# Will this change to a Trainium2 kernel pass its check?

The kernel runs 3 model parts in a row (beit, dsv2, gptneo) on the 8 cores of one Trainium2 chip. It is written with Tile and Bass and kept as a source tree under src/, which a build step joins into one file. The check builds it, runs it in the instruction-level simulator with the race detector on, and compares the outputs with a reference. The source before the change passes.

## The change

~~~diff
--- a/src/beit/attention.py
+++ b/src/beit/attention.py
@@ -4,7 +4,7 @@
 from src.common.gemm import chain
 from src.common.rows import evacuate
 from src.common.section import Section
-from src.common.types import ALU, BF
+from src.common.types import ALU, BF, CORES
 def load_bias(k, b):
     table = k.ins["beit_pos_bias"]
     for h in range(HEADS):
@@ -48,30 +48,42 @@
         h, i = units[u]
         dst = pT[h][:, :, i * 128:(i + 1) * 128]
         done["e", u] = s.on(engine, [turns[u % 2], pT[h]], lambda: evacuate(getattr(nc, engine), dst, turns[u % 2][:], nc), tickets(("T", u)))
-    def product(h):
-        last = [("e", h * TILES + i) for i in range(TILES)]
-        done["O", h] = s.pe([outs[h], b.v, pT[h]], lambda: chain(nc, outs[h][:], [(b.v[:, r, h, :], pT[h][:, r, :]) for r in range(TILES)]), tickets(*last))
-    def divide(h):
+    def product(u):
+        h, i = units[u]
+        cols = slice(i * 128, (i + 1) * 128)
+        done["O", u] = s.pe([outs[h], b.v, pT[h]], lambda: chain(nc, outs[h][:, cols], [(b.v[:, r, h, :], pT[h][:, r, cols]) for r in range(TILES)]), tickets(("e", u)))
+    def divide(h, first, last):
         mine, sums = slice(h * HEAD, (h + 1) * HEAD), slice((1 - h) * HEAD, (2 - h) * HEAD)
-        inverse = softmax.invert(k, s, total[mine, :], total, outs[h][sums, :], outs[h], tickets(("O", h)))
-        for cols, n, at in ((slice(0, FRONT), OWN_FRONT, 0), (slice(FRONT, None), OWN - OWN_FRONT, OWN_FRONT)):
-            view = lambda t, cols=cols, n=n: t[mine, cols].rearrange("p (s i) -> p s i", i=n)
-            s.dve([outs[h], total, b.mix], lambda v=view, a=at, c=n: nc.vector.tensor_tensor(b.mix[mine, :, a:a + c], v(outs[h]), v(total), ALU.mult), [inverse])
-    for step in ((score, 0), (score, 1), (score, 2), (bias, 0), (exp, 0), (bias, 1), (exp, 1), (score, 3), (bias, 2)):
-        step[0](step[1])
+        cols = slice(first * 128, last * 128)
+        inverse = softmax.invert(k, s, total[mine, cols], total, outs[h][sums, cols], outs[h], tickets(("O", h * TILES + last - 1)))
+        if first == 0:
+            move(h, mine, slice(0, FRONT), OWN_FRONT, slice(0, OWN_FRONT), slice(0, CORES), inverse)
+        for lo, hi in pieces(first, last):
+            n = OWN - OWN_FRONT
+            move(h, mine, slice(FRONT + lo * n, FRONT + hi * n), n, slice(OWN_FRONT, OWN), slice(lo, hi), inverse)
+    def move(h, mine, cols, n, at, cores, inverse):
+        view = lambda t: t[mine, cols].rearrange("p (s i) -> p s i", i=n)
+        s.dve([outs[h], total, b.mix], lambda: nc.vector.tensor_tensor(b.mix[mine, cores, at], view(outs[h]), view(total), ALU.mult), [inverse])
+    for u in range(3):
+        score(u)
+        bias(u)
+        exp(u)
+    score(3)
     for u in range(len(units)):
         turn(u)
         if u + 4 < len(units):
             score(u + 4)
-        if u + 2 < len(units):
-            exp(u + 2)
         if u + 3 < len(units):
             bias(u + 3)
-        out(u, "vector" if u % 2 else "scalar")
-        if u == TILES:
-            product(0)
-            divide(0)
-    product(1)
-    divide(1)
+            exp(u + 3)
+        if u > 0:
+            product(u - 1)
+        out(u, "scalar" if u in (3, 6) else "vector")
+    product(len(units) - 1)
+    divide(0, 0, TILES)
+    divide(1, 0, TILES)
     s.run()
+def pieces(first, last):
+    n = OWN - OWN_FRONT
+    return [(-(-(max(first * 128, FRONT) - FRONT) // n), (last * 128 - FRONT) // n)]
 
--- a/src/beit/prologue.py
+++ b/src/beit/prologue.py
@@ -1,5 +1,7 @@
 import concourse.bass as bass
+from src.beit import weights
 from src.beit.config import EPS, FRONT, J, OWN, OWN_FRONT, TILES
+from src.common.gemm import idle
 from src.common.norms import row_stats, rsqrt
 from src.common.rows import evacuate
 from src.common.types import ALU, BF, F32
@@ -10,28 +12,41 @@
     x, eng, rest = k.ins["beit_x"], k.nc.gpsimd, OWN - OWN_FRONT
     eng.dma_start(b.xo[0:OWN_FRONT, :], x[bass.ds(me * OWN_FRONT, OWN_FRONT), :])
     eng.dma_start(b.xo[OWN_FRONT:OWN, :], x[bass.ds(me * rest + FRONT, rest), :])
-def norm(k, b):
+def run(k, b):
+    bank = k.arena.ps("stat", [128, 512])
+    idle(k, bank, b.x[0][:, 0:512], 12)
+    weights.bias(k, b)
+    mv = k.arena.small("mv", [128, TILES, 2], F32)
+    rstd = k.arena.small("rstd1", [128, TILES], F32)
+    def stats(i):
+        row_stats(k, b.x[i], mv[:, i, :], k.arena.small("stats", [128, 2, 6], F32, bufs=2))
+    def scale(i):
+        rsqrt(k, rstd[:, i:i + 2], mv[:, i:i + 2, 1], EPS)
+    def apply(i):
+        k.nc.vector.tensor_scalar(b.hn[i][:], b.x[i][:], mv[:, i, 0:1], rstd[:, i:i + 1], ALU.subtract, ALU.mult)
+    stats(0)
+    stats(1)
+    scale(0)
+    stats(2)
+    apply(0)
+    apply(1)
+    stats(3)
+    scale(2)
+    weights.add_bias(k, b)
+    apply(2)
+    apply(3)
+    weights.gains(k, b)
+    for i in range(TILES):
+        turn(k, b, i)
+        if i == 1:
+            idle(k, bank, b.hn[0][:, 0:512], 4)
+def turn(k, b, i):
     nc = k.nc
-    for pair in range(TILES // 2):
-        mv = k.arena.small("mv", [128, 2, 2], F32, bufs=2)
-        rstd = k.arena.small("rstd1", [128, 2], F32, bufs=2)
-        for i in range(2):
-            stats = k.arena.small("stats", [128, 2, 6], F32, bufs=2)
-            row_stats(k, b.x[2 * pair + i], mv[:, i, :], stats)
-        rsqrt(k, rstd[:], mv[:, :, 1], EPS)
-        for i in range(2):
-            n = 2 * pair + i
-            normed = nc.vector.tensor_scalar(b.hn[n][:], b.x[n][:], mv[:, i, 0:1], rstd[:, i:i + 1], ALU.subtract, ALU.mult)
-    k.order.mark("beit rows", normed)
-def turn(k, b):
-    nc, ident = k.nc, k.consts.ident
-    for i in range(TILES):
-        ps = k.arena.ps("tr", [128, J, 128], BF)
-        cols = b.hn[i][:].rearrange("t (p j) -> t j p", j=J)
-        for j in range(J):
-            nc.tensor.transpose(ps[:, j, :], cols[:, j, :], ident[:])
-        out = b.hT[:, :, i * 128:(i + 1) * 128]
-        evacuate(nc.scalar if i % 2 else nc.vector, out, ps[:], nc)
+    ps = k.arena.ps("tr", [128, J, 128], BF)
+    cols = b.hn[i][:].rearrange("t (p j) -> t j p", j=J)
+    for j in range(J):
+        nc.tensor.transpose(ps[:, j, :], cols[:, j, :], k.consts.ident[:])
+    evacuate(nc.scalar if i % 2 else nc.vector, b.hT[:, :, i * 128:(i + 1) * 128], ps[:], nc)
 def turn_own(k, b):
     nc, ident = k.nc, k.consts.ident
     ps = k.arena.ps("tr", [128, J, OWN], BF)
--- a/src/beit/weights.py
+++ b/src/beit/weights.py
@@ -24,16 +24,17 @@
         (b.wup, [(b.wup[:], i["beit_w_up"][:, :].rearrange("(p j) n -> p j n", j=J))]),
         (b.wdown, [(b.wdown[:], i["beit_w_down"][:, :].rearrange("(p m) n -> p m n", m=M))]),
     ])
-def fold(k, b):
+def bias(k, b):
+    bias = vec(b, "b_a")
+    b.bias_ps, b.row_ps = k.arena.ps("mix", [128, 2]), k.arena.ps("gemm", [1, 128])
+    for w in range(2):
+        chain(k.nc, b.bias_ps[:, w:w + 1], [(b.wqkv[:, w, j, :], bias[:, j:j + 1]) for j in range(J)])
+    chain(k.nc, b.row_ps[:], [(bias[:, j:j + 1], b.wqkv[:, 2, j, :]) for j in range(J)])
+def add_bias(k, b):
+    k.nc.vector.tensor_tensor(b.beff[:, 0:2], b.bias_ps[:], b.cols[:, 0:2], ALU.add)
+    k.nc.vector.tensor_tensor(b.v_row[:], b.row_ps[:], b.bv_row[:], ALU.add)
+def gains(k, b):
     nc = k.nc
-    ps = k.arena.ps("stat", [128, 2])
-    row = k.arena.ps("mix", [1, 128])
-    bias = vec(b, "b_a")
-    for w in range(2):
-        chain(nc, ps[:, w:w + 1], [(b.wqkv[:, w, j, :], bias[:, j:j + 1]) for j in range(J)])
-    chain(nc, row[:], [(bias[:, j:j + 1], b.wqkv[:, 2, j, :]) for j in range(J)])
-    nc.vector.tensor_tensor(b.beff[:, 0:2], ps[:], b.cols[:, 0:2], ALU.add)
-    nc.vector.tensor_tensor(b.v_row[:], row[:], b.bv_row[:], ALU.add)
     nc.scalar.copy(b.gain[:], vec(b, "g_a"))
     slices = b.wqkv[:].rearrange("p w j n -> p j w n")
     fold_gain(k, nc.scalar, slices[:, 0:J // 2], b.gain[:, 0:J // 2], J // 2)
--- a/src/common/gemm.py
+++ b/src/common/gemm.py
@@ -4,12 +4,12 @@
         inst = nc.tensor.matmul(out, lhsT, rhs, start=first and i == 0, stop=last and i == end)
     return inst
 def warm(k, section, bank, rhs, tile, count):
-    def emit():
-        for _ in range(count):
-            inst = k.nc.tensor.matmul(bank[:, 0:rhs.shape[1]], k.consts.ident[:], rhs, start=True, stop=True)
-        return inst
     if count:
-        section.pe([bank, tile, k.consts.ident], emit)
+        section.pe([bank, tile, k.consts.ident], lambda: idle(k, bank, rhs, count))
+def idle(k, bank, rhs, count):
+    for _ in range(count):
+        inst = k.nc.tensor.matmul(bank[:, 0:rhs.shape[1]], k.consts.ident[:], rhs, start=True, stop=True)
+    return inst
 def fold_ranks(nc, out, ident, slots):
     chain(nc, out, [(ident, s) for s in slots])
 
--- a/src/dsv2/close.py
+++ b/src/dsv2/close.py
@@ -1,7 +1,7 @@
-from src.dsv2.config import J, OWN, T
+from src.dsv2.config import J, OWN
 from src.common.gemm import fold_ranks
 from src.common.rows import to_rows
-from src.common.types import ALU, BF, CORES
+from src.common.types import ALU, CORES
 def reduce(k, d, h):
     nc = k.nc
     js = slice(h * J, (h + 1) * J)
@@ -10,9 +10,9 @@
     nc.vector.tensor_tensor(d.y1T[h][:], ps[:], d.x3[:, js, :], ALU.add)
 def rows(k, d, h):
     to_rows(k, d.y1n[h], d.y1T[h], "tr", [k.nc.vector, k.nc.scalar])
-def landing(k, h):
-    return k.nc.dram_tensor(f"y1_rows{h}", [T, J * 128], BF)
-def store(k, d, h, box, rows):
-    box.gather(d.y1n[h][:], "R t d -> S (R t) d")
-    k.nc.sync.dma_start(k.outs[1][:, h * J * 128:(h + 1) * J * 128], rows[:, :])
+def send(d, h, box):
+    box.gather(d.y1n[h][:], "R t d -> S t R d")
+def store(k, d, h):
+    cols = slice(h * J * 128, (h + 1) * J * 128)
+    k.nc.sync.dma_start(k.outs[1][:, cols].rearrange("(r t) d -> t r d", t=OWN), d.rowsR[h][:])
 
--- a/src/dsv2/plan.py
+++ b/src/dsv2/plan.py
@@ -95,4 +95,5 @@
         sb = self.sb
         self.y1T = [sb("act", 27 * KB + 768 * h, [P, J, OWN], BF, f"y1T{h}") for h in range(HALVES)]
         self.y1n = [sb("act", 2 * KB * h, [OWN, J * P], BF, f"y1n{h}") for h in range(HALVES)]
+        self.rowsR = [sb("w_moe", 16 * KB * (h + 1), [OWN, CORES, J * P], BF, f"rowsR{h}") for h in range(HALVES)]
 
--- a/src/schedule.py
+++ b/src/schedule.py
@@ -35,7 +35,7 @@
         begin(k, b, d, g)
         beit(k, b, d)
         dsv2(k, d, b, g)
-        gptneo(k, g, d)
+        tail(k, d, g)
 def begin(k, b, d, g):
     b.weights()
     b.entry()
@@ -60,25 +60,23 @@
     dsv2_weights.second(k, d)
 def beit(k, b, d):
     with k.exchange.open(b.mixR[:]) as (mix,):
-        beit_prologue.turn_own(k, b)
-        beit_merge.prepare(k, b)
-        beit_prologue.norm(k, b)
-        beit_prologue.turn(k, b)
-        beit_weights.fold(k, b)
+        beit_prologue.run(k, b)
         beit_qkv.run(k, b)
         dsv2_fold.natural(k, d)
         beit_attention.run(k, b)
         beit_merge.send(b, mix)
     b.middle()
     with k.exchange.open(*(t[:] for t in b.h2R)) as h2:
+        beit_prologue.turn_own(k, b)
+        beit_merge.prepare(k, b)
         beit_weights.fold_up(k, b)
-        dsv2_fold.tables(k, d)
         beit_merge.run(k, b)
         beit_ffn.norm(k, b, h2)
     beit_close.prepare(k, b)
     b.ffn()
     with k.exchange.open(*(t[:] for t in b.partR)) as part:
         dsv2_weights.gate(k, d, after="beit h1")
+        dsv2_fold.tables(k, d)
         dsv2_fold.weights(k, d)
         beit_ffn.up(k, b)
         beit_ffn.down(k, b, part)
@@ -107,9 +105,6 @@
         dsv2_merge.reduce(k, d)
         dsv2_moe_norm.run(k, d, h3)
     behind_moe(k, d, b, g)
-    with k.exchange.open(*(t[:] for t in (*d.lastR, *d.part7R))) as boxes:
-        dsv2_moe_up.run(k, d)
-        dsv2_moe_down.run(k, d, boxes[:2], boxes[2:])
 def behind_moe(k, d, b, g):
     d.down_weights()
     g.weights()
@@ -123,26 +118,29 @@
     with k.exchange.open(d.xlR[:], rows[:, :, :]) as (xl, y0):
         dsv2_moe_norm.share_last(k, d, xl)
         beit_close.store(k, b, y0, rows)
-def gptneo(k, g, d):
-    gptneo_keys.turn(k, g)
+def tail(k, d, g):
     d.close()
     g.entry()
     g.heads()
     g.close()
-    rows = [dsv2_close.landing(k, h) for h in range(2)]
-    with k.exchange.open(*(r[:, :] for r in rows), g.partR[:]) as (y1a, y1b, y2):
+    with k.exchange.open(*(t[:] for t in (*d.lastR, *d.part7R, *d.rowsR, g.partR))) as (l0, l1, p0, p1, y1a, y1b, y2):
+        dsv2_moe_up.run(k, d)
+        dsv2_moe_down.run(k, d, (l0, l1), (p0, p1))
+        gptneo_keys.turn(k, g)
         dsv2_close.reduce(k, d, 0)
         dsv2_close.rows(k, d, 0)
-        dsv2_close.store(k, d, 0, y1a, rows[0])
+        dsv2_close.send(d, 0, y1a)
         gptneo_enter.run(k, g, d.lastR, d.xlR[:, 7])
+        dsv2_close.store(k, d, 0)
         gptneo_close.prepare(k, g)
         gptneo_qkv.run(k, g)
-        dsv2_close.reduce(k, d, 1)
         gptneo_attention.scores(k, g)
         gptneo_attention.soft(k, g)
+        dsv2_close.reduce(k, d, 1)
         gptneo_attention.mix(k, g)
         gptneo_close.project(k, g, y2)
         dsv2_close.rows(k, d, 1)
-        dsv2_close.store(k, d, 1, y1b, rows[1])
+        dsv2_close.send(d, 1, y1b)
         gptneo_close.store(k, g)
+        dsv2_close.store(k, d, 1)
 
~~~

## Review

The diff adds rowsR in src/dsv2/plan.py at 16 KB times (h + 1) of the "w_moe" region, and lets a remote gather write it while the mixture-of-experts weights may still be in use. This look asks which tiles that plan places in "w_moe", at what offsets, and in which phase each is created.

~~~text
$ cat -n src/dsv2/plan.py | sed -n '1,80p'
1	from src.dsv2.config import EXPERT, HALVES, HEADS, HTILES, J, L, LAST, N, NOPE, OWN, QDIM, SHARED, T, TILES, VDIM
2	from src.common.types import BF, CORES, F32, P
3	KB = 1024
4	class Plan:
5	    def __init__(self, k):
6	        self.sb, self.small = k.arena.sb, k.arena.small
7	    def tables(self):
8	        sb = self.sb
9	        self.gains = self.small("gains", [P, 2, HALVES, J], BF)
10	        self.g_c = self.small("g_c", [P, L], BF)
11	        self.cos = self.small("cosT", [P, T], BF)
12	        self.sin = self.small("sinT", [P, T], BF)
13	        self.own_cos = sb("w_eff", 15 * KB, [P, OWN], BF, "own_cos")
14	        self.own_sin = sb("w_eff", 15 * KB + 128, [P, OWN], BF, "own_sin")
15	        self.staged = sb("w_moe", 0, [P, 2, TILES + 1, 32], BF, "staged")
16	    def natural(self):
17	        return self.sb("w_moe", KB, [P, 2, P], BF, "natural", bufs=4)
18	    def raw(self):
19	        sb = self.sb
20	        self.wq_raw = sb("w_raw", 0, [P, HALVES, J, HEADS * QDIM], BF, "wq_raw")
21	        self.wkv_raw = sb("w_raw", 12 * KB, [P, HALVES, J, L * P + 64], BF, "wkv_raw")
22	    def attention_weights(self):
23	        sb = self.sb
24	        self.wq = sb("w_eff", 0, [P, J, HEADS * QDIM], BF, "wq")
25	        self.wkv = sb("w_eff", 6 * KB, [P, J, L * P + 64], BF, "wkv")
26	        self.wlift = sb("w_att", 0, [P, L, HEADS * (NOPE + VDIM)], BF, "wlift")
27	        self.wo2 = sb("w_att", 4 * KB, [P, HEADS, N * P], BF, "wo2")
28	    def moe_weights(self):
29	        sb = self.sb
30	        self.wg = sb("w_moe", 0, [P, HALVES, J, EXPERT], BF, "wg")
31	        self.wu = sb("w_moe", 22 * KB, [P, HALVES, J, EXPERT], BF, "wu")
32	        self.wsg = sb("w_moe", 44 * KB, [P, HALVES, J, SHARED], BF, "wsg")
33	        self.wsu = sb("w_moe", 49 * KB + 512, [P, HALVES, J, SHARED], BF, "wsu")
34	    def down_weights(self):
35	        self.wd = self.sb("w_raw", 0, [P, HTILES, N * P], BF, "wd")
36	    def entry(self):
37	        sb = self.sb
38	        self.sq2 = sb("act", 24 * KB, [P, J, OWN], BF, "sq2")
39	        self.rstd2 = sb("act", 26 * KB, [P, OWN], F32, "rstd2")
40	        self.n = sb("act", 0, [P, J, OWN], BF, "n")
41	        self.nR = sb("act", KB, [P, CORES, J, OWN], BF, "nR")
42	    def latents(self):
43	        sb = self.sb
44	        self.lsq = sb("act", 26 * KB + 256, [P, L, OWN], BF, "lsq")
45	        self.lrstd = sb("act", 27 * KB + 256, [P, OWN], F32, "lrstd")
46	        self.lt = sb("act", 27 * KB + 512, [P, L, OWN], F32, "lt")
47	        self.kr = sb("act", 28 * KB + 512, [64, OWN], BF, "kr")
48	        self.krt = sb("act", 28 * KB + 640, [P, 2, OWN], F32, "krt")
49	        self.kv = sb("act", 7 * KB, [P, L + 1, OWN], BF, "kv")
50	        self.kvR = sb("act", 7 * KB + 512, [P, CORES, L + 1, OWN], BF, "kvR")
51	        self.kvC = sb("act", 12 * KB, [P, L + 1, T], BF, "kvC")
52	    def heads(self):
53	        sb = self.sb
54	        self.q = sb("act", 16 * KB, [P, HEADS, T], BF, "q")
55	        self.qr = sb("act", 17 * KB + 512, [P, T], BF, "qr")
56	        self.qrot = sb("act", 18 * KB + 256, [P, T], BF, "qrot")
57	        self.qt = sb("act", 28 * KB, [P, 2, T], F32, "qt")
58	        self.kn = sb("act", 20 * KB, [P, HEADS, T], BF, "kn")
59	        self.v2 = sb("act", 21 * KB + 512, [P, TILES, HEADS * VDIM], BF, "v2")
60	        self.total = sb("act", 33 * KB + 512, [P, T], F32, "total2")
61	        self.mix2 = sb("act", 32 * KB, [P, HEADS, T], BF, "mix2")
62	    def probs(self):
63	        return [self.sb("act", 24 * KB + 768 * i, [P, T], BF, f"p2{i}") for i in range(3)]
64	    def turned(self):
65	        return [self.sb("act", 27 * KB + 2304 * h, [P, TILES, T], BF, f"pT2{h}") for h in range(HEADS)]
66	    def merge(self):
67	        sb = self.sb
68	        self.part5 = [sb("act", 6 * KB * h, [P, CORES, J, OWN], BF, f"part5{h}") for h in range(HALVES)]
69	        self.part5R = [sb("act", (38 + 6 * h) * KB, [P, CORES, J * OWN], BF, f"part5R{h}") for h in range(HALVES)]
70	        self.x3 = sb("act", 24 * KB, [P, N, OWN], F32, "x3")
71	        self.sq3 = sb("act", 27 * KB, [P, N, OWN], BF, "sq3")
72	        self.xg = sb("act", 28 * KB + 512, [P, N, OWN], F32, "xg")
73	        self.h3 = [sb("act", 33 * KB + 512 + 768 * h, [P, J, OWN], BF, f"h3{h}") for h in range(HALVES)]
74	        self.h3R = [sb("act", (12 + 6 * h) * KB, [P, CORES, J, OWN], BF, f"h3R{h}") for h in range(HALVES)]
75	        self.rstd3 = sb("act", 10 * KB + 768, [P, OWN], F32, "rstd3")
76	    def moe(self):
77	        sb = self.sb
78	        self.hid2 = sb("act", 0, [P, HTILES, T], BF, "hid2")
79	        self.part7 = [sb("act", (38 + 6 * h) * KB, [P, CORES, J, OWN], BF, f"part7{h}") for h in range(HALVES)]
80	        self.part7R = [sb("act", (12 + 6 * h) * KB, [P, CORES, J * OWN], BF, f"part7R{h}") for h in range(HALVES)]
~~~

The plan places wg at 0, wu at 22 KB, wsg at 44 KB and wsu at 49.5 KB of "w_moe", so rowsR at 16 KB and 32 KB overlaps weights that dsv2_moe_up.run likely still reads. This look asks where the regions, the arena's sb, small and ps and the exchange's open and gather are defined, and who else names "w_moe".

~~~text
$ grep -rnE '"w_moe"|def (sb|small|ps|open|gather|mark|wait|small|scatter|begin|close|run|finish|pe|on|idle)\(|class |"stat"|"mix", \[|"gemm", \[|KB = ' src
src/gptneo/close.py:11:    ps = k.arena.ps("gemm", [128, N, B])
src/gptneo/close.py:18:    ps = k.arena.ps("gemm", [128, N * B])
src/gptneo/plan.py:3:KB = 1024
src/gptneo/plan.py:4:class Plan:
src/gptneo/plan.py:40:    def close(self):
src/gptneo/plan.py:43:        self.partR = sb("w_moe", 0, [P, CORES, N * B], BF, "part9R")
src/gptneo/plan.py:45:        self.y = sb("w_moe", 4 * KB, [B, N * P], BF, "y2n")
src/gptneo/enter.py:5:def run(k, g, partials, residual):
src/gptneo/enter.py:13:    stat = k.arena.ps("stat", [128, B])
src/gptneo/attention.py:13:    own = k.arena.ps("stat", [PAIRS, 1])
src/gptneo/attention.py:27:    own = k.arena.ps("stat", [128, PAIRS])
src/gptneo/attention.py:30:    ps = k.arena.ps("mix", [128, PAIRS])
src/gptneo/qkv.py:4:def run(k, g):
src/gptneo/qkv.py:6:    ps = k.arena.ps("gemm", [128, 3, HEADS, B])
src/schedule.py:32:def run(tc, ins, outs):
src/schedule.py:39:def begin(k, b, d, g):
src/common/section.py:2:class Section:
src/common/section.py:7:    def pe(self, tiles, fn, after=()):
src/common/section.py:13:    def on(self, engine, tiles, fn, after=()):
src/common/section.py:24:    def run(self):
src/common/arena.py:4:KB = 1024
src/common/arena.py:12:    "w_moe": (102 * KB, 55 * KB),
src/common/arena.py:15:BANKS = {"tr": (0, 2), "score": (2, 2), "gemm": (4, 2), "mix": (6, 1), "stat": (7, 1)}
src/common/arena.py:16:class Arena:
src/common/arena.py:27:    def sb(self, region, at, shape, dtype, name, bufs=1):
src/common/arena.py:35:    def small(self, name, shape, dtype, bufs=1):
src/common/arena.py:43:    def ps(self, group, shape, dtype=F32, bank=None, bufs=None, name="ps"):
src/common/stream.py:2:class Stream:
src/common/order.py:3:class Order:
src/common/order.py:6:    def mark(self, name, inst):
src/common/order.py:8:    def wait(self, inst, name):
src/common/machine.py:7:class Machine:
src/common/consts.py:4:class Consts:
src/common/exchange.py:3:class Box:
src/common/exchange.py:6:    def gather(self, src, pattern, mark=None):
src/common/exchange.py:8:    def scatter(self, src, pattern, mark=None):
src/common/exchange.py:15:class Exchange:
src/common/exchange.py:19:    def open(self, *dsts):
src/beit/close.py:16:        ps = k.arena.ps("gemm", [128, J // 2, OWN])
src/beit/merge.py:13:def run(k, b):
(86 lines in all)
~~~

The grep, cut at 40 of 86 lines, places the regions, BANKS and sb, small and ps in src/common/arena.py, where "stat", "mix" and "tr" have fixed banks, and the exchange in src/common/exchange.py; gptneo's partR also lies in "w_moe" at 0. This look asks how the arena maps a name or overlapping bytes to a tile, and whether a new tile waits for the old ones.

~~~text
$ cat -n src/common/arena.py | sed -n '1,62p'
1	from contextlib import ExitStack
2	import concourse.bass as bass
3	from src.common.types import F32
4	KB = 1024
5	BANK = 2 * KB
6	REGIONS = {
7	    "const": (0, 6 * KB),
8	    "w_a": (6 * KB, 38 * KB),
9	    "w_raw": (44 * KB, 30 * KB),
10	    "w_eff": (74 * KB, 16 * KB),
11	    "w_att": (90 * KB, 12 * KB),
12	    "w_moe": (102 * KB, 55 * KB),
13	    "act": (157 * KB, 50 * KB),
14	}
15	BANKS = {"tr": (0, 2), "score": (2, 2), "gemm": (4, 2), "mix": (6, 1), "stat": (7, 1)}
16	class Arena:
17	    def __init__(self, tc):
18	        self.tc = tc
19	        self.stack = ExitStack()
20	        self.places, self.cursor = {}, 0
21	    def __enter__(self):
22	        self.sbuf = self.stack.enter_context(self.tc.tile_pool(name="arena", bufs=1))
23	        self.psum = self.stack.enter_context(self.tc.tile_pool(name="banks", bufs=1, space=bass.MemoryType.PSUM))
24	        return self
25	    def __exit__(self, *exc):
26	        return self.stack.__exit__(*exc)
27	    def sb(self, region, at, shape, dtype, name, bufs=1):
28	        start, size = REGIONS[region]
29	        width = dtype_size(dtype)
30	        for n in shape[1:]:
31	            width *= n
32	        width = -(-width // 32) * 32
33	        assert at % 32 == 0 and at + width * bufs <= size, (region, name, at, width, bufs, size)
34	        return self.sbuf.tile(list(shape), dtype, offset=start + at, bufs=bufs, tag=f"{name}@{start + at}", name=name)
35	    def small(self, name, shape, dtype, bufs=1):
36	        if name not in self.places:
37	            width = dtype_size(dtype)
38	            for n in shape[1:]:
39	                width *= n
40	            self.places[name] = self.cursor
41	            self.cursor += -(-width // 32) * 32 * bufs
42	        return self.sb("const", self.places[name], shape, dtype, name, bufs)
43	    def ps(self, group, shape, dtype=F32, bank=None, bufs=None, name="ps"):
44	        first, count = BANKS[group]
45	        if bank is not None:
46	            first, count = first + bank, 1
47	        return self.psum.tile(list(shape), dtype, offset=first * BANK, bufs=bufs or count, tag=f"{group}{first}x{bufs or count}", name=name, padded_shape=None)
48	def dtype_size(dtype):
49	    return 4 if dtype == F32 else 2
~~~

From the same grep, src/common/exchange.py defines Box.gather, Box.scatter and Exchange.open. This look asks how a remote write is ordered against the receiver's earlier reads of the destination, which matters for rowsR, lastR, part7R and partR now opened together.

~~~text
$ cat -n src/common/exchange.py | sed -n '1,70p'
1	from contextlib import contextmanager
2	GROUPS = [list(range(8))]
3	class Box:
4	    def __init__(self, k, cc, dst, landed):
5	        self.k, self.cc, self.dst, self.landed = k, cc, dst, landed
6	    def gather(self, src, pattern, mark=None):
7	        self._send(src, mark, repeat=pattern)
8	    def scatter(self, src, pattern, mark=None):
9	        self._send(src, mark, rearrange=pattern)
10	    def _send(self, src, mark, **form):
11	        inc = self.cc.remote_dma_broadcast_einops(self.dst, src, remote_sem=self.landed, **form)
12	        wait = self.cc.wait_inc(self.landed, inc, acquire=[self.dst], block_collective=mark is not None)
13	        if mark:
14	            self.k.order.mark(mark, wait)
15	class Exchange:
16	    def __init__(self, k):
17	        self.k = k
18	    @contextmanager
19	    def open(self, *dsts):
20	        with self.k.tc.collective(replica_groups=GROUPS, shared_outs=list(dsts), sems=len(dsts)) as cc:
21	            yield [Box(self.k, cc, dst, landed) for dst, landed in zip(dsts, cc.sems)]
~~~

exchange.py lines 18 to 21 pass every opened tile as shared_outs of one collective, and arena.py lines 27 to 34 place a tile by raw offset, so rowsR, created by d.close() before dsv2_moe_up.run, overlaps older tiles; those lines do not show any ordering. This look asks where the library treats shared_outs, tile placement at an offset and the release of overlapping tiles.

~~~text
$ grep -rnE 'shared_outs|def (tile|collective|wait_inc|remote_dma_broadcast_einops)\(|[Oo]verlap.*(tile|slot|release)|(tile|slot|release).*[Oo]verlap' lib/concourse
(library or docs, not printed)
~~~

That grep pointed to src-external files: lib/concourse/tile_autobufs.py line 3614 holds a check on live tiles placed over each other, and lib/concourse/tile.py line 692 holds the collective's shared_outs. It did not show the rule itself. This look asks, around that check, whether a placed tile lives from its creation, from the collective's entry or from its first write.

~~~text
$ cat -n lib/concourse/tile_autobufs.py | sed -n '3574,3640p'
(library or docs, not printed)
~~~

Those lines show that in the automatic packer a tile placed on bytes with accesses still ahead is an error, since it would make a backward wait and could close a cycle; they do not show where a life begins. The earlier library grep also named lib/concourse/tile.py line 692. This look asks what the collective's entry does with shared_outs.

~~~text
$ cat -n lib/concourse/tile.py | sed -n '676,755p'
(library or docs, not printed)
~~~

Those lines do not show what the entry itself waits for. The diff also moves turn_own, beit_merge.prepare and dsv2_fold.tables across tile placements: staged lies at "w_moe" 0, where wg lies too. This look asks, in src/schedule.py, when staged, wg, middle(), ffn() and moe() are created and loaded.

~~~text
$ cat -n src/schedule.py | sed -n '38,117p'
38	        gptneo(k, g, d)
39	def begin(k, b, d, g):
40	    b.weights()
41	    b.entry()
42	    beit_prologue.load(k, b)
43	    beit_weights.vectors(k, b)
44	    beit_weights.first(k, b)
45	    b.heads()
46	    beit_attention.load_bias(k, b)
47	    k.consts.build()
48	    me = k.nc.gpsimd.partition_id()
49	    beit_prologue.load_own(k, b, me)
50	    beit_qkv.ones(k, b)
51	    beit_weights.second(k, b)
52	    d.tables()
53	    d.raw()
54	    d.attention_weights()
55	    d.moe_weights()
56	    g.vectors()
57	    dsv2_weights.vectors(k, d, me)
58	    gptneo_weights.vectors(k, g)
59	    dsv2_weights.first(k, d)
60	    dsv2_weights.second(k, d)
61	def beit(k, b, d):
62	    with k.exchange.open(b.mixR[:]) as (mix,):
63	        beit_prologue.turn_own(k, b)
64	        beit_merge.prepare(k, b)
65	        beit_prologue.norm(k, b)
66	        beit_prologue.turn(k, b)
67	        beit_weights.fold(k, b)
68	        beit_qkv.run(k, b)
69	        dsv2_fold.natural(k, d)
70	        beit_attention.run(k, b)
71	        beit_merge.send(b, mix)
72	    b.middle()
73	    with k.exchange.open(*(t[:] for t in b.h2R)) as h2:
74	        beit_weights.fold_up(k, b)
75	        dsv2_fold.tables(k, d)
76	        beit_merge.run(k, b)
77	        beit_ffn.norm(k, b, h2)
78	    beit_close.prepare(k, b)
79	    b.ffn()
80	    with k.exchange.open(*(t[:] for t in b.partR)) as part:
81	        dsv2_weights.gate(k, d, after="beit h1")
82	        dsv2_fold.weights(k, d)
83	        beit_ffn.up(k, b)
84	        beit_ffn.down(k, b, part)
85	    b.close()
86	def dsv2(k, d, b, g):
87	    d.entry()
88	    d.latents()
89	    with k.exchange.open(d.nR[:], d.kvR[:]) as (n, kv):
90	        beit_close.reduce(k, b)
91	        dsv2_enter.run(k, d, b.y0T, n)
92	        dsv2_latent.run(k, d, kv)
93	    d.heads()
94	    d.merge()
95	    with k.exchange.open(*(t[:] for t in d.part5R)) as part:
96	        beit_close.rows(k, b)
97	        dsv2_query.run(k, d)
98	        dsv2_latent.unpack(k, d)
99	        dsv2_lift.run(k, d)
100	        dsv2_weights.up(k, d, after="dsv2 lifted")
101	        dsv2_attention.run(k, d)
102	        dsv2_merge.project(k, d, part)
103	    with k.exchange.open(*(t[:] for t in d.h3R)) as h3:
104	        d.moe()
105	        d.gates()
106	        dsv2_moe_up.spread_gates(k, d)
107	        dsv2_merge.reduce(k, d)
108	        dsv2_moe_norm.run(k, d, h3)
109	    behind_moe(k, d, b, g)
110	    with k.exchange.open(*(t[:] for t in (*d.lastR, *d.part7R))) as boxes:
111	        dsv2_moe_up.run(k, d)
112	        dsv2_moe_down.run(k, d, boxes[:2], boxes[2:])
113	def behind_moe(k, d, b, g):
114	    d.down_weights()
115	    g.weights()
116	    g.keys()
117	    g.values()
~~~

The diff puts tables() behind gate() in the part exchange, while in the printed schedule tables() runs in the h2 exchange before gate(); wg is created in begin(). Open hazards: staged against wg, rowsR against wg, wu and wsg, the dropped mark "beit rows", and attention's buffers. This look asks who reads and writes staged, wg and own_cos, and who waits for "beit rows".

~~~text
$ grep -rnE 'staged|own_cos|d\.natural|d\.wg\b|d\.wu\b|d\.wsg|"beit rows"|"w_moe"|order\.(wait|mark)|def (gate|up|tables)\(|"beit h1"|self\.marks' src
src/gptneo/plan.py:43:        self.partR = sb("w_moe", 0, [P, CORES, N * B], BF, "part9R")
src/gptneo/plan.py:45:        self.y = sb("w_moe", 4 * KB, [B, N * P], BF, "y2n")
src/schedule.py:69:        dsv2_fold.natural(k, d)
src/schedule.py:81:        dsv2_weights.gate(k, d, after="beit h1")
src/common/arena.py:12:    "w_moe": (102 * KB, 55 * KB),
src/common/stream.py:15:                self.k.order.wait(section, after)
src/common/order.py:5:        self.tc, self.marks = k.tc, {}
src/common/order.py:7:        self.marks[name] = inst
src/common/order.py:11:        return self.tc.issue_after(self.marks[name].ins)
src/common/order.py:14:        self.tc.add_manual_dep(inst.ins if isinstance(inst, bass.BassInstruction) else inst, self.marks[name].ins.name, info, reason=f"behind {name}")
src/common/exchange.py:14:            self.k.order.mark(mark, wait)
src/beit/prologue.py:25:    k.order.mark("beit rows", normed)
src/beit/merge.py:22:    k.order.mark("beit merged", x1)
src/beit/ffn.py:17:def up(k, b):
src/dsv2/latent.py:27:    nc.vector.tensor_tensor(d.krt[:, 0, :], rot[:, 0, :], d.own_cos[:], ALU.mult)
src/dsv2/moe_up.py:30:        expert, shared = ((d.wg, d.wsg), (d.wu, d.wsu))[which]
src/dsv2/plan.py:7:    def tables(self):
src/dsv2/plan.py:13:        self.own_cos = sb("w_eff", 15 * KB, [P, OWN], BF, "own_cos")
src/dsv2/plan.py:15:        self.staged = sb("w_moe", 0, [P, 2, TILES + 1, 32], BF, "staged")
src/dsv2/plan.py:17:        return self.sb("w_moe", KB, [P, 2, P], BF, "natural", bufs=4)
src/dsv2/plan.py:30:        self.wg = sb("w_moe", 0, [P, HALVES, J, EXPERT], BF, "wg")
src/dsv2/plan.py:31:        self.wu = sb("w_moe", 22 * KB, [P, HALVES, J, EXPERT], BF, "wu")
src/dsv2/plan.py:32:        self.wsg = sb("w_moe", 44 * KB, [P, HALVES, J, SHARED], BF, "wsg")
src/dsv2/plan.py:33:        self.wsu = sb("w_moe", 49 * KB + 512, [P, HALVES, J, SHARED], BF, "wsu")
src/dsv2/fold.py:22:        nat = d.natural()
src/dsv2/fold.py:24:        c, s = d.staged[0:rows, 0, i, :], d.staged[0:rows, 1, i, :]
src/dsv2/fold.py:30:def tables(k, d):
src/dsv2/fold.py:36:            whole, own = ((d.cos, d.own_cos), (d.sin, d.own_sin))[n]
src/dsv2/lift.py:10:        k.order.mark("dsv2 lifted", kn)
src/dsv2/weights.py:12:        nc.gpsimd.dma_start(d.staged[:, n, 0:TILES, :], table[:, :].rearrange("(i p) c -> p i c", p=128))
src/dsv2/weights.py:13:        nc.gpsimd.dma_start(d.staged[0:OWN, n, TILES, :], table[bass.ds(me * OWN, OWN), :])
src/dsv2/weights.py:26:def gate(k, d, after):
src/dsv2/weights.py:27:    k.stream.load([(d.wg, pieces(d.wg, k.ins["dsv2_w_gate"][0]))], after)
src/dsv2/weights.py:28:def up(k, d, after):
src/dsv2/weights.py:31:        (d.wu, pieces(d.wu, i["dsv2_w_up"][0])),
src/dsv2/weights.py:32:        (d.wsg, [(d.wsg[:], by_halves(i["dsv2_w_sg"][:, :]))]),
~~~

No order.wait on "beit rows" appears in the 36 lines of the list, so that name is likely unused. src/dsv2/weights.py 12-13 fill staged, line 27 loads wg, and src/dsv2/fold.py reads staged into a "natural" tile that wg also covers. This look asks whether natural() or the moved tables() makes the last reads of those tiles.

~~~text
$ cat -n src/dsv2/fold.py | sed -n '1,60p'
1	from src.dsv2.config import HALVES, HEADS, J, NOPE, OWN, TILES
2	from src.common.types import ALU, BF
3	def weights(k, d):
4	    dve = k.nc.vector
5	    for raw, eff in ((d.wkv_raw, d.wkv), (d.wq_raw, d.wq)):
6	        for j in range(J):
7	            dve.tensor_scalar_mul(raw[:, 0, j, :], raw[:, 0, j, :], d.gains[:, 0, 0, j:j + 1])
8	            for out, cols in columns(raw is d.wq_raw):
9	                a, b = (raw[:, h, j, :] if cols is None else raw[:, h, j, :].rearrange("p (e c) -> p e c", e=HEADS)[:, :, cols] for h in range(HALVES))
10	                o = eff[:, j, out] if cols is None else eff[:, j, out].rearrange("p (e c) -> p e c", e=HEADS)
11	                dve.scalar_tensor_tensor(o, b, d.gains[:, 0, 1, j:j + 1], a, ALU.mult, ALU.add)
12	def columns(query):
13	    if not query:
14	        return [(slice(None), None)]
15	    plain = HEADS * NOPE
16	    return [(slice(0, plain), slice(0, NOPE)), (slice(plain, None), slice(NOPE, None))]
17	def natural(k, d):
18	    pool = k.nc.gpsimd
19	    d.nat = []
20	    for i in range(TILES + 1):
21	        rows = 128 if i < TILES else OWN
22	        nat = d.natural()
23	        d.nat.append((nat, rows))
24	        c, s = d.staged[0:rows, 0, i, :], d.staged[0:rows, 1, i, :]
25	        pool.tensor_copy(nat[0:rows, 0, :].rearrange("p (b c) -> p b c", b=4), c.unsqueeze(1).broadcast_to([rows, 4, 32]))
26	        sines = nat[0:rows, 1, :].rearrange("p (b h c) -> p b h c", b=2, h=2)
27	        twice = s.unsqueeze(1).broadcast_to([rows, 2, 32])
28	        pool.tensor_scalar_mul(sines[:, :, 0, :], twice, -1.0)
29	        pool.tensor_copy(sines[:, :, 1, :], twice)
30	def tables(k, d):
31	    nc = k.nc
32	    for i, (nat, rows) in enumerate(d.nat):
33	        ps = k.arena.ps("tr", [128, 2, 128], BF)
34	        for n in range(2):
35	            nc.tensor.transpose(ps[:, n, 0:rows], nat[0:rows, n, :], k.consts.ident[0:rows, 0:rows])
36	            whole, own = ((d.cos, d.own_cos), (d.sin, d.own_sin))[n]
37	            out = whole[:, i * 128:(i + 1) * 128] if i < TILES else own[:]
38	            nc.scalar.copy(out, ps[:, n, 0:rows])
~~~

Lines 33-35 show the moved tables() makes PE transposes of the nat tiles, at "w_moe" 1 to 3 KB, inside wg's 0 to 22 KB, while gate() now loads wg earlier in program order. Those lines do not show which access waits. This look asks what docs/ says of a tile placed over one with reads still ahead: a wait on release, a cycle, or stale bytes.

~~~text
$ grep -rnE '[Dd]eadlock|[Oo]verlapping (tile|byte|address|range|offset)|offset=|released? (when|after|once|at|by|on)|last (use|access|read)|shared_outs|same bytes' docs
(library or docs, not printed)
~~~

The grep pointed to docs/trainium-docs/programming-models/02-tile.md, lines 48 and 62: the first write of a tile placed by offset waits for the end of use of tiles written earlier on its bytes, and the compile stops with a deadlock at an instruction whose source tile and destination tile are two tiles that share bytes. So first-write order decides, and turn_own now writes after h2R's entry. This look asks where xo, turn_own's output, hn, x and h2R lie in "act", from the diff's names.

~~~text
$ grep -rnE '\bsb\(|evacuate\(|xo\[|xo\b.*ident|def (middle|entry|heads|ffn|prepare|turn_own)\(' src/beit
src/beit/prologue.py:11:    eng.dma_start(b.xo[0:OWN_FRONT, :], x[bass.ds(me * OWN_FRONT, OWN_FRONT), :])
src/beit/prologue.py:12:    eng.dma_start(b.xo[OWN_FRONT:OWN, :], x[bass.ds(me * rest + FRONT, rest), :])
src/beit/prologue.py:34:        evacuate(nc.scalar if i % 2 else nc.vector, out, ps[:], nc)
src/beit/prologue.py:35:def turn_own(k, b):
src/beit/prologue.py:38:    cols = b.xo[:].rearrange("t (p j) -> t j p", j=J)
src/beit/close.py:7:def prepare(k, b):
src/beit/merge.py:6:def prepare(k, b):
src/beit/plan.py:9:        self.wqkv = sb("w_a", 0, [P, 3, J, P], BF, "wqkv")
src/beit/plan.py:10:        self.wo = sb("w_a", 6 * KB, [P, CORES, J * P], BF, "wo")
src/beit/plan.py:11:        self.wup = sb("w_a", 22 * KB, [P, J, HID], BF, "wup")
src/beit/plan.py:12:        self.wdown = sb("w_a", 30 * KB, [P, M, J * P], BF, "wdown")
src/beit/plan.py:19:    def entry(self):
src/beit/plan.py:21:        self.x = [sb("act", 2 * KB * i, [P, J * P], BF, f"x{i}") for i in range(TILES)]
src/beit/plan.py:22:        self.hn = [sb("act", 8 * KB + 2 * KB * i, [P, J * P], BF, f"hn{i}") for i in range(TILES)]
src/beit/plan.py:23:        self.hT = sb("act", 16 * KB, [P, J, T], BF, "hT")
src/beit/plan.py:24:        self.xo = sb("act", 41 * KB, [OWN, J * P], BF, "xo")
src/beit/plan.py:25:        self.xoT = sb("act", 47 * KB, [P, J, OWN], F32, "xoT")
src/beit/plan.py:26:    def heads(self):
src/beit/plan.py:28:        self.qT = sb("act", 24 * KB, [P, T], BF, "qT")
src/beit/plan.py:29:        self.kT = sb("act", 25 * KB, [P, T], BF, "kT")
src/beit/plan.py:30:        self.v = sb("act", 33 * KB + 512, [P, TILES, HEADS, P], BF, "v")
src/beit/plan.py:31:        self.bias = sb("act", 27 * KB, [P, HEADS, 896], BF, "bias")
src/beit/plan.py:32:        self.raw_bias = sb("act", 37 * KB, [P, HEADS, 896], BF, "raw_bias")
src/beit/plan.py:33:        self.mix = sb("act", 45 * KB, [P, CORES, OWN], BF, "mix")
src/beit/plan.py:34:        self.mixR = sb("act", 46 * KB, [P, CORES, OWN], BF, "mixR")
src/beit/plan.py:37:        s = [sb("act", (16 + 2 * i) * KB, [P, T], F32, f"s{i}") for i in range(3)]
src/beit/plan.py:38:        p = [sb("act", 30 * KB + 512 + KB * i, [P, T], BF, f"p{i}") for i in range(3)]
src/beit/plan.py:39:        sums = sb("act", 22 * KB, [P, T], F32, "sums")
src/beit/plan.py:42:        return [self.sb("act", (37 + 4 * h) * KB, [P, TILES, T], BF, f"pT{h}") for h in range(HEADS)]
src/beit/plan.py:43:    def middle(self):
src/beit/plan.py:45:        self.x1 = sb("act", 28 * KB, [P, J, OWN], F32, "x1")
src/beit/plan.py:46:        self.c = sb("act", 30 * KB, [P, J, OWN], F32, "c")
src/beit/plan.py:47:        self.sq = sb("act", 32 * KB, [P, J, OWN], BF, "sq")
src/beit/plan.py:48:        self.x1b = sb("act", 33 * KB, [P, J, OWN], BF, "x1b")
src/beit/plan.py:49:        self.rstd = sb("act", 49 * KB, [P, OWN], F32, "rstd")
src/beit/plan.py:50:        self.h2 = [sb("act", 34 * KB + 512 * i, [P, J // 2, OWN], BF, f"h2{i}") for i in range(2)]
src/beit/plan.py:51:        self.h2R = [sb("act", 4 * KB * i, [P, CORES, J // 2, OWN], BF, f"h2R{i}") for i in range(2)]
src/beit/plan.py:52:    def ffn(self):
src/beit/plan.py:54:        self.hid = sb("act", 8 * KB, [P, M, T], BF, "hid")
src/beit/plan.py:56:        self.part = [sb("act", (12 + 4 * i) * KB, [P, CORES, half, OWN], BF, f"part{i}") for i in range(2)]
(45 lines in all)
~~~

The grep places xo at "act" 41 KB (plan.py:24), xoT at 47 KB and h2R at 0 and 4 KB, and shows pT at 37 and 41 KB (line 42), so pT[1] starts on the first byte of xo. turn_own now reads xo after attention writes pT[1]. Does the build find the cycle between that write, the PE product and the later transposes?

## Verdict

1. The diff moves turn_own from before beit_attention.run into the h2 exchange after it. xo, loaded in begin() (schedule.py:49), starts at "act" 41 KB (beit/plan.py:24), as does pT[1] (line 42).
2. Before, turn_own's reads of xo preceded attention. Now pT[1]'s first write, in out(), must wait for xo's users (02-tile.md:48), including turn_own. product() reads pT[1] on PE earlier in written order than turn_own. If PE keeps that order, write, product and turn_own form a cycle. A scheduler that hoists turn_own could escape; likely its "tr" slot also waits for attention's turns, whose bank was not read. This risk weighs most: deadlock.
3. gate() (schedule.py:81) now precedes tables(). nat at "w_moe" 1 KB lies inside wg (dsv2/plan.py:17, 30), and fold.py:35 still reads it. The wg load waits for those transposes; no return edge was seen, but stream.py stayed unread, so this is open.
4. rowsR at 16 and 32 KB covers wg, wu and wsg, used at moe_up.py:30. The entry likely waits for those reads; the old part7R covered h3R at equal offsets (dsv2/plan.py:74, 80). Whether Pool then blocks is open.
5. Open: attention's probability buffers, PSUM banks of the new prologue, the later reduce(1) against gptneo tiles. "beit rows" showed no waiter in the list.

Forecast: deadlock.

## The check

~~~text
tile_stack_beit_dsv2_gptneo.py: 45 modules, 1551 lines
E   concourse.bass_interp.DeadlockException: Deadlock detected!
E   Tile wd_1606 (needed by I-2837, InstRemoteWaitInc from src/common/stream.py:11) is waiting for a slot of tag 'wd@45056' of pool 'arena' (bufs=1); live tiles on the bytes of that tag's free slots: wkv_raw_225, wq_raw_224.
E   Tile wqkv3_1607 (needed by I-2847, InstRemoteWaitInc from src/common/stream.py:11) is waiting for a slot of tag 'wqkv3@6144' of pool 'arena' (bufs=1); live tiles on the bytes of that tag's free slots: wo_103, wup_104.
E   Tile v_past_1611 (needed by I-2852, InstRemoteWaitInc from src/common/stream.py:11) is waiting for a slot of tag 'v_past@92160' of pool 'arena' (bufs=1); live tiles on the bytes of that tag's free slots: wlift_228, wo2_229.
E   Tile wo3_1608 (needed by I-2857, InstRemoteWaitInc from src/common/stream.py:11) is waiting for a slot of tag 'wo3@30720' of pool 'arena' (bufs=1); live tiles on the bytes of that tag's free slots: wdown_105, wup_104.
E   Tile wg_230 (needed by I-2736, InstRemoteWaitInc from src/common/stream.py:11) is waiting for a slot of tag 'wg@104448' of pool 'arena' (bufs=1); live tiles on the bytes of that tag's free slots: natural_455, natural_459, natural_463, natural_467.
E   Tile pT1_488 (needed by I-2717, InstRemoteWaitInc from src/common/section.py:31) is waiting for a slot of tag 'pT1@202752' of pool 'arena' (bufs=1); live tiles on the bytes of that tag's free slots: xo_121.
E   If tiles on the same bytes must be live at the same time, give one of them other bytes, for example with offset= or a larger ring window.
Core 0 deadlocked waiting for tile slot wd_1606 (space=SB, bytes=3670016, tag=Some("wd@45056_arena_95")) in I-2837
Core 0 deadlocked waiting for tile slot wqkv3_1607 (space=SB, bytes=3145728, tag=Some("wqkv3@6144_arena_95")) in I-2847
Core 0 deadlocked waiting for tile slot v_past_1611 (space=SB, bytes=1048576, tag=Some("v_past@92160_arena_95")) in I-2852
Core 0 deadlocked waiting for tile slot wo3_1608 (space=SB, bytes=1048576, tag=Some("wo3@30720_arena_95")) in I-2857
Core 0 deadlocked waiting for tile slot wg_230 (space=SB, bytes=2883584, tag=Some("wg@104448_arena_95")) in I-2736
Core 0 deadlocked waiting for tile slot pT1_488 (space=SB, bytes=524288, tag=Some("pT1@202752_arena_95")) in I-2717
(cores stuck: [0]; every core's waits and its program are in check.log)
1 failed
~~~

## Finding the cause

The build names pT1 waiting for the bytes of xo, which answers the last question, and also wg waiting for the natural tiles, and four other stream loads waiting for other live tiles. This look asks, in src/beit/plan.py, which bytes of "act" are free while xo lives, so that xo and pT[1] need not share any.

~~~text
$ cat -n src/beit/plan.py | sed -n '1,72p'
1	from src.beit.config import HEADS, HID, J, M, OWN, T, TILES
2	from src.common.types import BF, CORES, F32, P
3	KB = 1024
4	class Plan:
5	    def __init__(self, k):
6	        self.sb, self.small = k.arena.sb, k.arena.small
7	    def weights(self):
8	        sb = self.sb
9	        self.wqkv = sb("w_a", 0, [P, 3, J, P], BF, "wqkv")
10	        self.wo = sb("w_a", 6 * KB, [P, CORES, J * P], BF, "wo")
11	        self.wup = sb("w_a", 22 * KB, [P, J, HID], BF, "wup")
12	        self.wdown = sb("w_a", 30 * KB, [P, M, J * P], BF, "wdown")
13	        self.vecs = self.small("vecs", [P, 8, J], BF)
14	        self.cols = self.small("cols", [P, 3 + M], BF)
15	        self.beff = self.small("beff", [P, 3 + M], F32)
16	        self.bv_row = self.small("bv_row", [1, P], BF)
17	        self.v_row = self.small("v_row", [1, P], BF)
18	        self.gain = self.small("gain", [P, J], F32)
19	    def entry(self):
20	        sb = self.sb
21	        self.x = [sb("act", 2 * KB * i, [P, J * P], BF, f"x{i}") for i in range(TILES)]
22	        self.hn = [sb("act", 8 * KB + 2 * KB * i, [P, J * P], BF, f"hn{i}") for i in range(TILES)]
23	        self.hT = sb("act", 16 * KB, [P, J, T], BF, "hT")
24	        self.xo = sb("act", 41 * KB, [OWN, J * P], BF, "xo")
25	        self.xoT = sb("act", 47 * KB, [P, J, OWN], F32, "xoT")
26	    def heads(self):
27	        sb = self.sb
28	        self.qT = sb("act", 24 * KB, [P, T], BF, "qT")
29	        self.kT = sb("act", 25 * KB, [P, T], BF, "kT")
30	        self.v = sb("act", 33 * KB + 512, [P, TILES, HEADS, P], BF, "v")
31	        self.bias = sb("act", 27 * KB, [P, HEADS, 896], BF, "bias")
32	        self.raw_bias = sb("act", 37 * KB, [P, HEADS, 896], BF, "raw_bias")
33	        self.mix = sb("act", 45 * KB, [P, CORES, OWN], BF, "mix")
34	        self.mixR = sb("act", 46 * KB, [P, CORES, OWN], BF, "mixR")
35	    def score(self):
36	        sb = self.sb
37	        s = [sb("act", (16 + 2 * i) * KB, [P, T], F32, f"s{i}") for i in range(3)]
38	        p = [sb("act", 30 * KB + 512 + KB * i, [P, T], BF, f"p{i}") for i in range(3)]
39	        sums = sb("act", 22 * KB, [P, T], F32, "sums")
40	        return s, p, self.small("low", [P, HEADS * TILES], F32), sums
41	    def turned(self):
42	        return [self.sb("act", (37 + 4 * h) * KB, [P, TILES, T], BF, f"pT{h}") for h in range(HEADS)]
43	    def middle(self):
44	        sb = self.sb
45	        self.x1 = sb("act", 28 * KB, [P, J, OWN], F32, "x1")
46	        self.c = sb("act", 30 * KB, [P, J, OWN], F32, "c")
47	        self.sq = sb("act", 32 * KB, [P, J, OWN], BF, "sq")
48	        self.x1b = sb("act", 33 * KB, [P, J, OWN], BF, "x1b")
49	        self.rstd = sb("act", 49 * KB, [P, OWN], F32, "rstd")
50	        self.h2 = [sb("act", 34 * KB + 512 * i, [P, J // 2, OWN], BF, f"h2{i}") for i in range(2)]
51	        self.h2R = [sb("act", 4 * KB * i, [P, CORES, J // 2, OWN], BF, f"h2R{i}") for i in range(2)]
52	    def ffn(self):
53	        sb = self.sb
54	        self.hid = sb("act", 8 * KB, [P, M, T], BF, "hid")
55	        half = J // 2
56	        self.part = [sb("act", (12 + 4 * i) * KB, [P, CORES, half, OWN], BF, f"part{i}") for i in range(2)]
57	        self.partR = [sb("act", (20 + 4 * i) * KB, [P, CORES, half * OWN], BF, f"partR{i}") for i in range(2)]
58	    def close(self):
59	        sb = self.sb
60	        self.y0T = sb("act", 35 * KB, [P, J, OWN], BF, "y0T")
61	        self.y0n = sb("act", 36 * KB, [OWN, J * P], BF, "y0n")
~~~

Printed rows leave "act" 14 to 16 KB free between hn and hT while xo lives: hn ends at 14 KB with TILES of 3 (plan.py:22-23). The log also shows wg stuck at src/common/stream.py:11. This look asks how a stream load is issued and on which engine, to decide whether wg's wait for the natural tiles is a second cycle.

~~~text
$ cat -n src/common/stream.py | sed -n '1,40p'
1	RING = 4
2	class Stream:
3	    def __init__(self, k):
4	        self.k, self.turn = k, 0
5	        self.ring = [k.tc.alloc_semaphore(f"stream{i}") for i in range(RING)]
6	    def load(self, loads, after=None):
7	        tc = self.k.tc
8	        for tile, pieces in loads:
9	            sem = self.ring[self.turn % RING]
10	            self.turn += 1
11	            with tc.tile_critical(name=f"load{self.turn}", done={(sem, 16 * len(pieces)): [tile]}) as section:
12	                for dst, src in pieces:
13	                    self.k.nc.sync.dma_start(dst, src).then_inc(sem, 16)
14	            if after:
15	                self.k.order.wait(section, after)
~~~

A stream load issues its DMAs on nc.sync as one critical section, so wg's wait for the natural tiles can end once tables() runs on PE, and no cycle follows from these lines. This look asks, from the log's gptneo tiles and partR at src/gptneo/plan.py:43, whether a gptneo tile overlaps y1T[1] at "act" 27.75 KB, which the moved reduce(1) writes.

~~~text
$ cat -n src/gptneo/plan.py | sed -n '1,46p'
1	from src.gptneo.config import B, HALVES, HEAD, HEADS, J, N, PAIRS, PAST
2	from src.common.types import BF, CORES, F32, P
3	KB = 1024
4	class Plan:
5	    def __init__(self, k):
6	        self.sb, self.small = k.arena.sb, k.arena.small
7	    def vectors(self):
8	        self.vecs = self.small("vecs3", [P, 3, N], BF)
9	    def weights(self):
10	        sb = self.sb
11	        self.wqkv = sb("w_a", 0, [P, 3, N, HEADS * HEAD], BF, "wqkv3")
12	        self.wo = sb("w_a", 24 * KB, [P, HEADS, N * P], BF, "wo3")
13	    def keys(self):
14	        self.k_past = self.sb("w_eff", 0, [P, PAIRS, HEAD], BF, "k_past")
15	        self.keysT = self.sb("w_eff", 8 * KB, [P, PAIRS, PAST], BF, "keysT")
16	    def values(self):
17	        self.v_past = self.sb("w_att", 0, [P, PAIRS, HEAD], BF, "v_past")
18	    def entry(self):
19	        sb = self.sb
20	        self.x = sb("act", 5 * KB + 512, [P, N, B], BF, "x3b")
21	        self.x32 = sb("act", 6 * KB, [P, N, B], F32, "x32")
22	        self.c = sb("act", 7 * KB, [P, N, B], F32, "c3")
23	        self.sq = sb("act", 8 * KB, [P, N, B], BF, "sq33")
24	        self.hT = sb("act", 9 * KB, [P, N, B], BF, "hT3")
25	        self.rstd = sb("act", 9 * KB + 512, [P, B], F32, "rstd33")
26	    def heads(self):
27	        sb, at = self.sb, 9 * KB + 576
28	        self.q32 = sb("act", at, [P, HEADS, B], F32, "q32")
29	        self.q = sb("act", at + 128, [P, HEADS, B], BF, "q3")
30	        self.prod = sb("act", at + 192, [P, PAIRS], F32, "prod")
31	        self.v = sb("act", at + 320, [P, PAIRS], F32, "v3")
32	        self.sT = sb("act", at + 448, [P, PAIRS], F32, "sT")
33	        self.pT = sb("act", at + 576, [P, PAIRS], BF, "pT3")
34	        self.pv = sb("act", at + 640, [P, PAIRS], F32, "pv")
35	        self.mix = sb("act", at + 768, [P, HEADS, B], BF, "mix3")
36	        self.s = sb("act", 29 * KB, [PAIRS, PAST + 1], F32, "s3")
37	        self.p = sb("act", 29 * KB + 544, [PAIRS, PAST + 1], BF, "p3")
38	        self.pn = sb("act", 29 * KB + 832, [PAIRS, P], BF, "pn")
39	        self.small = sb("act", 29 * KB + 1088, [PAIRS, 4], F32, "small3")
40	    def close(self):
41	        sb = self.sb
42	        self.part = sb("act", 30 * KB + 512, [P, N * B], BF, "part9")
43	        self.partR = sb("w_moe", 0, [P, CORES, N * B], BF, "part9R")
44	        self.yT = sb("act", 31 * KB, [P, N, B], BF, "y2T")
45	        self.y = sb("w_moe", 4 * KB, [B, N * P], BF, "y2n")
~~~

src/beit/merge.py holds prepare(), which the diff moves after middle() with turn_own. This look asks which tiles prepare() and run() read and write, so that a new place for xo and the later first write of xoT leave no second cycle.

~~~text
$ cat -n src/beit/merge.py | sed -n '1,34p'
1	from src.beit.config import J, OWN
2	from src.beit.weights import vec
3	from src.common.gemm import chain
4	from src.common.norms import across
5	from src.common.types import ALU, CORES, F32
6	def prepare(k, b):
7	    nc = k.nc
8	    tmp = k.arena.small("tmp", [128, J], F32)
9	    nc.gpsimd.tensor_tensor(tmp[:], vec(b, "b_o"), vec(b, "ls_a"), ALU.mult)
10	    nc.gpsimd.tensor_tensor(b.xoT[:], b.xoT[:], across(tmp[:], OWN), ALU.add)
11	def send(b, box):
12	    box.scatter(b.mix[:], "R p S i -> S p R i")
13	def run(k, b):
14	    nc = k.nc
15	    ps = k.arena.ps("gemm", [128, J, OWN])
16	    cols = b.wo[:].rearrange("p r (q j) -> p r j q", j=J)
17	    for j in range(J):
18	        chain(nc, ps[:, j, :], [(cols[:, r, j, :], b.mixR[:, r, :]) for r in range(CORES)])
19	    nc.vector.tensor_tensor(b.x1[:], ps[:], across(vec(b, "ls_a"), OWN), ALU.mult)
20	    x1 = nc.vector.tensor_tensor(b.x1[:], b.x1[:], b.xoT[:], ALU.add)
21	    nc.scalar.copy(b.x1b[:], b.x1[:])
22	    k.order.mark("beit merged", x1)
~~~

src/gptneo/plan.py places no "act" tile from 27.75 to 28.5 KB, so y1T[1] meets none there, and src/beit/merge.py shows prepare() using xoT on gpsimd, with run() reading it after mixR; neither adds a cycle. This patch moves xo to the gap at 14 KB. Does the build then order pT[1] and turn_own?

The build names pT1_488, needed by the attention section at src/common/section.py:31, waiting for the bytes of xo_121. src/beit/plan.py:24 puts xo at "act" 41 KB and line 42 puts pT[1] at 41 KB. The change moved beit_prologue.turn_own in src/schedule.py from before beit_attention.run to after it, into the h2 exchange. So the attention section needs xo released, while turn_own, which reads xo, comes behind that section on PE. Neither can go first. The natural tiles under wg wait for tables(), which also stands behind attention; wd, wqkv3, v_past and wo3 are likely stuck behind the same block. "act" 14 to 16 KB lies between hn and hT and holds no tile of the entry, heads, score, turned or middle phases.

~~~diff
--- a/src/beit/plan.py
+++ b/src/beit/plan.py
@@ -21,7 +21,7 @@
         self.x = [sb("act", 2 * KB * i, [P, J * P], BF, f"x{i}") for i in range(TILES)]
         self.hn = [sb("act", 8 * KB + 2 * KB * i, [P, J * P], BF, f"hn{i}") for i in range(TILES)]
         self.hT = sb("act", 16 * KB, [P, J, T], BF, "hT")
-        self.xo = sb("act", 41 * KB, [OWN, J * P], BF, "xo")
+        self.xo = sb("act", 14 * KB, [OWN, J * P], BF, "xo")
         self.xoT = sb("act", 47 * KB, [P, J, OWN], F32, "xoT")
     def heads(self):
         sb = self.sb
~~~

The build should no longer report pT1 waiting for xo, and wg should get its bytes once tables() has read the natural tiles. The kernel likely passes; the chief doubt is the tail, where the exchange opens rowsR over expert weights still in use.

~~~text
tile_stack_beit_dsv2_gptneo.py: 45 modules, 1551 lines
E   concourse.bass_interp.DeadlockException: Deadlock detected!
E   Tile wd_1606 (needed by I-2837, InstRemoteWaitInc from src/common/stream.py:11) is waiting for a slot of tag 'wd@45056' of pool 'arena' (bufs=1); live tiles on the bytes of that tag's free slots: wkv_raw_225, wq_raw_224.
E   Tile wqkv3_1607 (needed by I-2847, InstRemoteWaitInc from src/common/stream.py:11) is waiting for a slot of tag 'wqkv3@6144' of pool 'arena' (bufs=1); live tiles on the bytes of that tag's free slots: wo_103, wqkv_102, wup_104.
E   Tile v_past_1611 (needed by I-2852, InstRemoteWaitInc from src/common/stream.py:11) is waiting for a slot of tag 'v_past@92160' of pool 'arena' (bufs=1); live tiles on the bytes of that tag's free slots: wlift_228, wo2_229.
E   Tile wo3_1608 (needed by I-2857, InstRemoteWaitInc from src/common/stream.py:11) is waiting for a slot of tag 'wo3@30720' of pool 'arena' (bufs=1); live tiles on the bytes of that tag's free slots: wdown_105, wup_104.
E   Tile hn3_119 (needed by I-330, InstTensorScalarPtr from src/beit/prologue.py:26) is waiting for a slot of tag 'hn3@175104' of pool 'arena' (bufs=1); live tiles on the bytes of that tag's free slots: xo_121.
E   Tile wg_230 (needed by I-2736, InstRemoteWaitInc from src/common/stream.py:11) is waiting for a slot of tag 'wg@104448' of pool 'arena' (bufs=1); live tiles on the bytes of that tag's free slots: natural_455, natural_459, natural_463, natural_467.
E   If tiles on the same bytes must be live at the same time, give one of them other bytes, for example with offset= or a larger ring window.
Core 0 deadlocked waiting for tile slot wd_1606 (space=SB, bytes=3670016, tag=Some("wd@45056_arena_95")) in I-2837
Core 0 deadlocked waiting for tile slot wqkv3_1607 (space=SB, bytes=3145728, tag=Some("wqkv3@6144_arena_95")) in I-2847
Core 0 deadlocked waiting for tile slot v_past_1611 (space=SB, bytes=1048576, tag=Some("v_past@92160_arena_95")) in I-2852
Core 0 deadlocked waiting for tile slot wo3_1608 (space=SB, bytes=1048576, tag=Some("wo3@30720_arena_95")) in I-2857
Core 0 deadlocked waiting for tile slot hn3_119 (space=SB, bytes=262144, tag=Some("hn3@175104_arena_95")) in I-330
Core 0 deadlocked waiting for tile slot wg_230 (space=SB, bytes=2883584, tag=Some("wg@104448_arena_95")) in I-2736
(cores stuck: [0]; every core's waits and its program are in check.log)
1 failed
~~~

The build now reports hn3 waiting for xo: hn has a fourth tile, so the count of three used before was wrong and 14 to 16 KB is not free. "w_eff" holds own_cos, wq and wkv from the later part exchange. This look asks which tiles in src lie in "w_eff" and which tile counts beit and the others use.

~~~text
$ grep -rnE '"w_eff"|^(TILES|T|OWN|OWN_FRONT|FRONT|J|HEADS|M|HID|N|B|HALVES|EXPERT|HTILES|L|QDIM)\b.*=' src
src/gptneo/config.py:2:B, D, HEAD, PAST, EPS = 16, 2048, 128, 128, 1e-5
src/gptneo/config.py:3:HEADS = 2
src/gptneo/config.py:5:HALVES, J = 2, 8
src/gptneo/config.py:6:N = HALVES * J
src/gptneo/plan.py:14:        self.k_past = self.sb("w_eff", 0, [P, PAIRS, HEAD], BF, "k_past")
src/gptneo/plan.py:15:        self.keysT = self.sb("w_eff", 8 * KB, [P, PAIRS, PAST], BF, "keysT")
src/common/arena.py:10:    "w_eff": (74 * KB, 16 * KB),
src/common/rows.py:2:J = 8
src/beit/config.py:2:T, D, HEAD, EPS = 512, 1024, 64, 1e-6
src/beit/config.py:3:HEADS = 2
src/beit/config.py:4:J = D // 128
src/beit/config.py:5:TILES = T // 128
src/beit/config.py:6:HID = 512
src/beit/config.py:7:M = HID // 128
src/beit/config.py:9:FRONT = 128
src/beit/config.py:10:OWN, OWN_FRONT = 64, 16
src/dsv2/config.py:2:T, D, EPS = 384, 2048, 1e-6
src/dsv2/config.py:3:OWN = 48
src/dsv2/config.py:4:TILES = T // 128
src/dsv2/config.py:5:J = 8
src/dsv2/config.py:6:HALVES = 2
src/dsv2/config.py:7:N = HALVES * J
src/dsv2/config.py:8:HEADS = 2
src/dsv2/config.py:10:QDIM = NOPE + ROPE
src/dsv2/config.py:12:L = LAT // 128
src/dsv2/config.py:14:EXPERT, SHARED = 704, 176
src/dsv2/config.py:15:HTILES = 7
src/dsv2/plan.py:13:        self.own_cos = sb("w_eff", 15 * KB, [P, OWN], BF, "own_cos")
src/dsv2/plan.py:14:        self.own_sin = sb("w_eff", 15 * KB + 128, [P, OWN], BF, "own_sin")
src/dsv2/plan.py:24:        self.wq = sb("w_eff", 0, [P, J, HEADS * QDIM], BF, "wq")
src/dsv2/plan.py:25:        self.wkv = sb("w_eff", 6 * KB, [P, J, L * P + 64], BF, "wkv")
~~~

The list shows TILES of 4 for beit and, in "w_eff", wq, wkv, own_cos, own_sin, k_past and keysT alone; dsv2_fold.tables and dsv2_fold.weights write the first four after turn_own. Putting xo at "w_eff" 0 leaves it apart from the beit tiles. Does the build then schedule past attention?

The message first named pT1 waiting for xo: plan.py:24 put xo at "act" 41 KB, line 42 puts pT[1] there, and the change to src/schedule.py moved turn_own, the reader of xo, behind beit_attention.run, which writes pT[1]. The first patch moved xo to 14 KB on a wrong tile count. src/beit/config.py lines 2 and 5 give T 512 and TILES 4, so hn3 lies at 8 + 2 * 3 = 14 KB, and apply(3) at src/beit/prologue.py:26 now waits for turn_own in the same way. In "w_eff", wq lies at 0 and is written by dsv2_fold.weights in the part exchange, after turn_own in the h2 exchange, so its wait is for an earlier reader and closes no cycle.

~~~diff
--- a/src/beit/plan.py
+++ b/src/beit/plan.py
@@ -21,7 +21,7 @@
         self.x = [sb("act", 2 * KB * i, [P, J * P], BF, f"x{i}") for i in range(TILES)]
         self.hn = [sb("act", 8 * KB + 2 * KB * i, [P, J * P], BF, f"hn{i}") for i in range(TILES)]
         self.hT = sb("act", 16 * KB, [P, J, T], BF, "hT")
-        self.xo = sb("act", 14 * KB, [OWN, J * P], BF, "xo")
+        self.xo = sb("w_eff", 0, [OWN, J * P], BF, "xo")
         self.xoT = sb("act", 47 * KB, [P, J, OWN], F32, "xoT")
     def heads(self):
         sb = self.sb
~~~

No beit tile should wait for xo any more, and the build should pass attention and the h2 exchange. The kernel likely passes; a stop further on, in the part exchange with wg or in the tail with rowsR, remains possible.

~~~text
tile_stack_beit_dsv2_gptneo.py: 45 modules, 1551 lines
Relative error of output 0 in the simulator: 3.499e-03
Relative error of output 1 in the simulator: 6.154e-03
Relative error of output 2 in the simulator: 6.750e-03
1 passed
~~~

## Why

The change moves turn_own, which reads xo, in src/schedule.py from before beit_attention.run to after it. In src/beit/plan.py xo and pT[1] both started at "act" 41 KB, so the attention section waited for xo's bytes while xo's reader stood behind attention; the build deadlocked with pT1 waiting for xo. With only xo's place changed, to "w_eff" 0, the kernel passed. The runs do not isolate what kept turn_own from going first.

The first try slipped by counting three beit tiles: src/beit/config.py gives T 512, so TILES is 4, and hn3 fills 14 to 16 KB, where xo had been put.

In these runs the build deadlocked where xo's reader stood behind the first write of another tile on xo's bytes (pT1, then hn3), and went through where it stood ahead.

Read before the verdict: src/dsv2/plan.py:1-80, src/common/arena.py:1-62, src/common/exchange.py:1-70, lib/concourse/tile_autobufs.py:3574-3640, lib/concourse/tile.py:676-755, src/schedule.py:38-117, src/dsv2/fold.py:1-60.
